# Will this change to a Trainium2 kernel pass its check?

The kernel runs 3 model parts in a row (beit, dsv2, gptneo) on the 8 cores of one Trainium2 chip. It is written with Tile and Bass and kept as a source tree under src/, which a build step joins into one file. The check builds it, runs it in the instruction-level simulator with the race detector on, and compares the outputs with a reference. The source before the change passes.

## The change

~~~diff
--- a/src/beit/attention.py
+++ b/src/beit/attention.py
@@ -6,23 +6,25 @@
 def run(env, t):
     nc, sb = env.nc, env.sb
     here, start, pT = slice(t * 128, (t + 1) * 128), 384 - 128 * t, sb[f"beit.pT{t % 2}"]
-    turned = env.ps.take(TURN, (HEADS, TT, 128), BF)
+    lanes = [slice(h * DH, (h + 1) * DH) for h in range(HEADS)]
+    ps, inverse = [sb[f"beit.p{(2 * t + h) % 4}"] for h in range(HEADS)], []
     for h in range(HEADS):
-        lanes = slice(h * DH, (h + 1) * DH)
         s = env.ps.take(WIDE, (T,))
         accumulate(nc, s[:], [
             (env.k["flip"], sb["beit.bias"][:, h, start : start + T]),
-            (sb["beit.qT"][lanes, here], sb["beit.kT"][lanes, :]),
+            (sb["beit.qT"][lanes[h], here], sb["beit.kT"][lanes[h], :]),
         ])
-        p = sb[f"beit.p{(2 * t + h) % 4}"]
-        softmax.rows(env, p[:], s[:])
+        inverse.append(softmax.weights(env, ps[h][:], s[:]))
+    yield
+    turned = env.ps.take(TURN, (HEADS, TT, 128), BF)
+    for h in range(HEADS):
         for r in range(TT):
-            nc.tensor.transpose(turned[:, h, r, :], p[:, r * 128 : (r + 1) * 128], env.k["eye"])
+            nc.tensor.transpose(turned[:, h, r, :], ps[h][:, r * 128 : (r + 1) * 128], env.k["eye"])
         nc.scalar.copy(pT[:, h], turned[:, h])
+    yield
     mix = env.ps.take(SMALL, (128,))
     for h in range(HEADS):
-        lanes = slice(h * DH, (h + 1) * DH)
-        accumulate(nc, mix[lanes, :], [(sb["beit.v"][:, r, lanes], pT[:, h, r, :]) for r in range(TT)])
-    nc.vector.tensor_scalar(sb["beit.mixT"][:, t, :], mix[:], env.vec("beit.b_v"), None, ALU.add)
-    env.ex.swap(sb["beit.mix_all"][:, t], sb["beit.mixT"][:, t, :], "R p (S c) -> S p R c")
+        accumulate(nc, mix[:, lanes[h]], [(pT[:, h, r, :], sb["beit.v"][:, r, lanes[h]]) for r in range(TT)])
+        nc.vector.tensor_scalar(sb["beit.mix"][:, t, lanes[h]], mix[:, lanes[h]], inverse[h], None, ALU.mult)
+    env.ex.swap(sb["beit.mix_all"][:, t], sb["beit.mix"][:, t], "R (S t) c -> S (R t) c")
 
--- a/src/beit/config.py
+++ b/src/beit/config.py
@@ -9,13 +9,13 @@
 ORDER = (1, 2, 3, 0)
 SPEC = {
     "beit_w_q": (None, WAY8), "beit_w_k": (None, WAY8), "beit_w_v": (None, WAY8),
-    "beit_b_q": (WAY8,), "beit_b_k": (WAY8,), "beit_b_v": (WAY8,), "beit_pos_bias": (WAY8, None),
+    "beit_b_q": (WAY8,), "beit_b_k": (WAY8,), "beit_pos_bias": (WAY8, None),
     "beit_w_up": (None, WAY8), "beit_b_up": (WAY8,), "beit_w_down": (WAY8, None),
 }
 VECTORS = [
     *((n, f"beit_{n}", KT) for n in ("g_a", "b_a")),
-    *((n, f"beit_{n}", 1) for n in ("b_q", "b_k", "b_v")),
-    *((n, f"beit_{n}", KT) for n in ("b_o", "ls_a", "g_m", "b_m", "b_down", "ls_m")),
+    *((n, f"beit_{n}", 1) for n in ("b_q", "b_k")),
+    *((n, f"beit_{n}", KT) for n in ("b_v", "b_o", "ls_a", "g_m", "b_m", "b_down", "ls_m")),
     ("b_up", "beit_b_up", MT),
 ]
 
--- a/src/beit/ffn.py
+++ b/src/beit/ffn.py
@@ -2,6 +2,10 @@
 from src.common.banks import WIDE
 from src.common.matmul import accumulate
 from src.common.types import ACT
+def run(env, t):
+    up(env, t)
+    yield
+    down(env, t)
 def up(env, t):
     nc, sb, hid = env.nc, env.sb, env.sb[f"beit.hid{t % 2}"]
     acts = sb["beit.h2T_all"][:, t]
--- a/src/beit/finish.py
+++ b/src/beit/finish.py
@@ -8,6 +8,7 @@
     y = env.small.tile([128, KT, SHARE], F32, name="y")
     nc.vector.tensor_tensor(y[:], ps[:], env.vec.spread("beit.ls_m", SHARE), ALU.mult)
     nc.vector.tensor_tensor(sb["beit.yT"][:, t], y[:], sb["beit.base_m"][:, t], ALU.add)
+    yield
 def output(env):
     nc, sb = env.nc, env.sb
     flat, rows = sb["beit.y_flat"], sb["beit.y_rows"]
--- a/src/beit/plan.py
+++ b/src/beit/plan.py
@@ -17,7 +17,7 @@
     Buf("beit.bias", (HEADS, SPAN), BF, "start", "beit.attention"),
     *(Buf(f"beit.p{i}", (T,), BF, "beit.attention", "beit.attention") for i in range(4)),
     *(Buf(f"beit.pT{i}", (HEADS, TT, 128), BF, "beit.attention", "beit.attention") for i in range(2)),
-    Buf("beit.mixT", (TT, 128), BF, "beit.attention", "beit.attention"),
+    Buf("beit.mix", (TT, 128), BF, "beit.attention", "beit.attention"),
     Buf("beit.w_o", (8, D), BF, "start", "beit.ffn"),
     Buf("beit.x2T", (TT, KT, SHARE), F32, "beit.attention", "beit.ffn"),
     Buf("beit.base_m", (TT, KT, SHARE), F32, "beit.attention", "beit.ffn"),
@@ -29,7 +29,7 @@
     Buf("beit.yT", (TT, KT, SHARE), BF, "beit.ffn", "beit.output"),
     Buf("beit.y_flat", (KT, OWN), BF, "beit.output", "beit.output"),
     Buf("beit.y_rows", (D,), BF, "beit.output", "beit.output", OWN),
-    Buf("beit.mix_all", (TT, 8, SHARE), BF, "beit.qkv", "beit.ffn"),
+    Buf("beit.mix_all", (TT, 128), BF, "beit.qkv", "beit.ffn"),
     Buf("beit.h2T_all", (TT, 8, KT, SHARE), BF, "beit.qkv", "beit.ffn"),
     Buf("beit.parts", (TT, D), BF, "beit.qkv", "beit.ffn"),
 ]
--- a/src/beit/project.py
+++ b/src/beit/project.py
@@ -2,21 +2,27 @@
 from src.common import norms
 from src.common.banks import SMALL
 from src.common.matmul import accumulate
-from src.common.types import ALU, BF, SHARE
+from src.common.types import ALU, BF, F32, SHARE
 def run(env, t):
     nc, sb = env.nc, env.sb
     x2, own = sb["beit.x2T"][:, t], slice(t * SHARE, (t + 1) * SHARE)
     spread = lambda name: env.vec.spread(f"beit.{name}", SHARE)
+    turned = env.ps.take(SMALL, (8, SHARE), BF)
+    nc.tensor.transpose(turned[:], sb["beit.mix_all"][:, t], env.k["eye"])
+    mix = env.small.tile([128, 8, SHARE], BF, name="mixT")
+    nc.vector.tensor_tensor(mix[:], turned[:], spread("b_v"), ALU.add)
+    yield
     ps = env.ps.take(SMALL, (KT, SHARE))
     for m in range(KT):
-        accumulate(nc, ps[:, m, :], [(sb["beit.w_o"][:, r, m * 128 : (m + 1) * 128], sb["beit.mix_all"][:, t, r, :]) for r in range(8)])
+        accumulate(nc, ps[:, m, :], [(sb["beit.w_o"][:, r, m * 128 : (m + 1) * 128], mix[:, r, :]) for r in range(8)])
     nc.vector.tensor_tensor(x2, ps[:], spread("ls_a"), ALU.mult)
     nc.vector.tensor_tensor(x2, x2, sb["beit.base_a"][:, :, own], ALU.add)
     rounded = env.small.tile([128, KT, SHARE], BF, name="rounded")
     nc.scalar.copy(rounded[:], x2)
-    norms.columns_layer_norm(env, sb["beit.h2T"][:, t], x2, rounded[:], D, EPS, spread("g_m"), spread("b_m"))
+    yield
+    yield from norms.columns_layer_norm(env, sb["beit.h2T"][:, t], x2, rounded[:], D, EPS, spread("g_m"), spread("b_m"))
     env.ex.gather(sb["beit.h2T_all"][:, t], sb["beit.h2T"][:, t], "R p j t -> S p R j t")
-    base = sb["beit.base_m"][:, t]
-    nc.gpsimd.tensor_tensor(base, spread("b_down"), spread("ls_m"), ALU.mult)
-    nc.gpsimd.tensor_tensor(base, base, x2, ALU.add)
+    both = env.small.tile([128, KT], F32, name="bias_scale")
+    nc.vector.tensor_tensor(both[:], env.vec("beit.b_down"), env.vec("beit.ls_m"), ALU.mult)
+    nc.vector.tensor_tensor(sb["beit.base_m"][:, t], x2, both[:].unsqueeze(2).to_broadcast([128, KT, SHARE]), ALU.add)
 
--- a/src/common/norms.py
+++ b/src/common/norms.py
@@ -21,23 +21,23 @@
     _, blocks, n = x.shape
     ps = env.ps.take(SMALL, (n,))
     accumulate(env.nc, ps[:], [(env.k["ones"], x[:, j, :]) for j in range(blocks)])
-    return ps
+    return ps[:]
 def squares(env, x):
     sq = env.small.tile([128, *x.shape[1:]], BF, name="squares")
     env.nc.scalar.activation(sq[:], x, ACT.Square)
     return sq[:]
 def load_tables(env):
     env.nc.scalar.preload_act_table_set("natural_log_exp_and_others")
-def columns_rms(env, x, count, eps):
-    return rsqrt(env, column_sums(env, squares(env, x))[:], x.shape[2:], 1.0 / count, eps)
 def columns_layer_norm(env, out, x, bf, count, eps, gain, bias):
     nc, (_, blocks, n) = env.nc, x.shape
     over = lambda t: t[:].unsqueeze(1).to_broadcast([128, blocks, n])
     mean = env.small.tile([128, n], F32, name="mean")
-    nc.vector.tensor_scalar(mean[:], column_sums(env, bf)[:], 1.0 / count, None, ALU.mult)
+    nc.vector.tensor_scalar(mean[:], column_sums(env, bf), 1.0 / count, None, ALU.mult)
     c = env.small.tile([128, blocks, n], F32, name="centered")
     nc.vector.tensor_tensor(c[:], x, over(mean), ALU.subtract)
-    rstd = columns_rms(env, c[:], count, eps)
+    sq = squares(env, c[:])
+    yield
+    rstd = rsqrt(env, column_sums(env, sq), (n,), 1.0 / count, eps)
     nc.vector.tensor_tensor(c[:], c[:], over(rstd), ALU.mult)
     nc.vector.tensor_tensor(c[:], c[:], gain, ALU.mult)
     nc.vector.tensor_tensor(out, c[:], bias, ALU.add)
--- /dev/null
+++ b/src/common/order.py
@@ -0,0 +1,19 @@
+def run(*threads):
+    for thread in threads:
+        for _ in thread:
+            pass
+def pipeline(threads, lag=1):
+    active, threads, step = [], list(threads), 0
+    while active or threads:
+        if threads and step % lag == 0:
+            active.insert(0, threads.pop(0))
+        active = [t for t in active if next(t, active) is not active]
+        step += 1
+def weave(*threads):
+    active = list(threads)
+    while active:
+        active = [t for t in active if next(t, active) is not active]
+def chain(*threads):
+    for thread in threads:
+        yield from thread
+
--- a/src/common/softmax.py
+++ b/src/common/softmax.py
@@ -1,5 +1,5 @@
 from src.common.types import ACT, ALU, AX, F32
-def rows(env, out, s, scale=1.0):
+def weights(env, out, s, scale=1.0):
     nc, n = env.nc, s.shape[0]
     top = env.small.tile([128, 1], F32, name="top")
     nc.vector.tensor_reduce(top[:n], s, axis=AX.X, op=ALU.max, negate=True)
@@ -11,5 +11,8 @@
     nc.scalar.activation(out, s, ACT.Exp, bias=top[:n], scale=scale, accum_out=total[:n])
     inverse = env.small.tile([128, 1], F32, name="inverse")
     nc.vector.reciprocal(inverse[:n], total[:n])
-    nc.vector.tensor_scalar(out, out, inverse[:n], None, ALU.mult)
+    return inverse[:n]
+def rows(env, out, s, scale=1.0):
+    inverse = weights(env, out, s, scale)
+    env.nc.vector.tensor_scalar(out, out, inverse, None, ALU.mult)
 
--- a/src/dsv2/attention.py
+++ b/src/dsv2/attention.py
@@ -6,18 +6,21 @@
 def run(env, a):
     nc, sb, pT = env.nc, env.sb, env.sb[f"dsv2.pT{a % 2}"]
     here, n = slice(a * 128, (a + 1) * 128), (a + 1) * 128
-    turned = env.ps.take(TURN, (HEADS, TT, 128), BF)
+    ps = [sb[f"dsv2.p{h}"] for h in range(HEADS)]
     for h in range(HEADS):
         lanes = slice(h * ROPE, (h + 1) * ROPE)
         s = env.ps.take(WIDE, (T,))
         nc.tensor.matmul(s[:, :n], lhsT=sb["dsv2.qT"][:, h, here], rhs=sb["dsv2.kT"][:, h, :n], start=True, stop=False)
         nc.tensor.matmul(s[:, :n], lhsT=sb["dsv2.q_rotT"][lanes, here], rhs=sb["dsv2.k_rotT"][lanes, :n], start=False, stop=False)
         nc.tensor.matmul(s[:, here], lhsT=env.k["eye"], rhs=env.k["mask"], start=False, stop=True)
-        p = sb[f"dsv2.p{h}"]
-        softmax.rows(env, p[:, :n], s[:, :n], SCALE)
+        softmax.rows(env, ps[h][:, :n], s[:, :n], SCALE)
+    yield
+    turned = env.ps.take(TURN, (HEADS, TT, 128), BF)
+    for h in range(HEADS):
         for r in range(a + 1):
-            nc.tensor.transpose(turned[:, h, r, :], p[:, r * 128 : (r + 1) * 128], env.k["eye"])
+            nc.tensor.transpose(turned[:, h, r, :], ps[h][:, r * 128 : (r + 1) * 128], env.k["eye"])
         env.evac.copy(pT[:, h, : a + 1], turned[:, h, : a + 1])
+    yield
     mix = env.ps.take(SMALL, (HEADS, 128))
     for h in range(HEADS):
         accumulate(nc, mix[:, h, :], [(sb["dsv2.v"][:, r, h * 128 : (h + 1) * 128], pT[:, h, r, :]) for r in range(a + 1)])
--- a/src/dsv2/experts.py
+++ b/src/dsv2/experts.py
@@ -17,6 +17,7 @@
             weight = sb["dsv2.gate" if cols.stop <= EXPERT else "dsv2.gate_mixed"]
             nc.vector.tensor_tensor(silu[:n], silu[:n], weight[:n, here], ALU.mult)
         nc.vector.tensor_tensor(sb[f"dsv2.hid{a % 2}"][:n, m, :], ps[:n, 1, :], silu[:n], ALU.mult)
+        yield
 def down(env, a):
     nc, sb = env.nc, env.sb
     part, hid, w = sb[f"dsv2.part{a % 2}"], sb[f"dsv2.hid{a % 2}"], sb["dsv2.w_down"]
@@ -24,6 +25,7 @@
         ps = env.ps.take(WIDE, (512,))
         accumulate(nc, ps[:], [(hid[:n, m, :], w[:n, m, c : c + 512]) for m, n in enumerate(SIZES)])
         env.evac.copy(part[:, c : c + 512], ps[:])
+        yield
     if a == TT - 1:
         env.ex.gather(sb["neo.x_parts"][:], part[128 - SHARE :, :], "R t n -> S (R t) n")
     env.ex.swap(sb["dsv2.parts"][:, a], part[:], "R (S t) n -> S (R t) n")
--- a/src/dsv2/finish.py
+++ b/src/dsv2/finish.py
@@ -7,6 +7,7 @@
     ps = reduce.columns(env, sb["dsv2.parts"][:, a], KT)
     nc.vector.tensor_tensor(y, ps[:], sb["dsv2.x2T"][:, a], ALU.add)
     rows = sb["dsv2.y_rows"]
+    yield
     for c in range(0, KT, 8):
         turned = env.ps.take(TURN, (1024,), BF, SHARE)
         for j in range(8):
--- a/src/dsv2/hand.py
+++ b/src/dsv2/hand.py
@@ -1,5 +1,5 @@
 from src.common import norms
-from src.common.banks import SMALL
+from src.common.banks import SMALL, TURN
 from src.common.matmul import accumulate
 from src.common.types import ALU, BF, F32, SHARE
 from src.dsv2.config import EPS, HALF, KH, KL, LORA, ROPE
@@ -14,17 +14,21 @@
     for half in (0, 1):
         gain = env.vec("dsv2.g_a")[:, half * KH : (half + 1) * KH].unsqueeze(2).to_broadcast([128, KH, SHARE])
         nc.vector.tensor_tensor(h[:, half], y, gain, ALU.mult)
-    ps = env.ps.take(SMALL, (KL + 1, SHARE))
+    squares = norms.squares(env, y)
+    yield
+    ps = env.ps.take(TURN, (KL + 1, SHARE))
     product = lambda out, cols: accumulate(nc, out, [(w[:, half, j, cols], h[:, half, j, :]) for half in (0, 1) for j in range(KH)])
     for m in range(KL):
         product(ps[:, m, :], slice(m * 128, (m + 1) * 128))
     product(ps[:ROPE, KEY, :], slice(LORA, LORA + ROPE))
     v = env.small.tile([128, 2, SHARE], F32, name="both_v")
-    nc.vector.tensor_scalar(v[:, 0], norms.column_sums(env, norms.squares(env, y))[:], 1.0 / HALF, EPS, ALU.mult, ALU.add)
+    nc.vector.tensor_scalar(v[:, 0], norms.column_sums(env, squares), 1.0 / HALF, EPS, ALU.mult, ALU.add)
+    squares = norms.squares(env, ps[:, :KL])
     key = env.small.tile([128, SHARE], BF, name="key")
     nc.vector.tensor_copy(key[:ROPE], ps[:ROPE, KEY, :])
+    yield
     mean = env.small.tile([128, SHARE], F32, name="mean_lat")
-    nc.vector.tensor_scalar(mean[:], norms.column_sums(env, norms.squares(env, ps[:, :KL]))[:], 1.0 / LORA, None, ALU.mult)
+    nc.vector.tensor_scalar(mean[:], norms.column_sums(env, squares), 1.0 / LORA, None, ALU.mult)
     nc.vector.scalar_tensor_tensor(v[:, 1], v[:, 0], EPS, mean[:], ALU.mult, ALU.add)
     r = norms.rsqrt(env, v[:], (2, SHARE))
     lat = env.small.tile([128, KL, SHARE], F32, name="lat")
--- a/src/dsv2/lift.py
+++ b/src/dsv2/lift.py
@@ -8,6 +8,7 @@
     w = sb["dsv2.w_lift"][:].rearrange("p j (h c) -> p j h c", h=HEADS)
     nc.vector.tensor_copy(flat[:].rearrange("p j (r t) -> p r j t", r=8), lat[:, :, :KL, :])
     nc.scalar.copy(sb["dsv2.k_rotT"][:, here].rearrange("p (r t) -> p r t", r=8), lat[:, :, KEY, :])
+    yield
     ps = env.ps.take(WIDE, (HEADS, 128))
     for h in range(HEADS):
         accumulate(nc, ps[:, h, :], [(w[:, j, h, :DV], flat[:, j, :]) for j in range(KL)])
--- a/src/dsv2/project.py
+++ b/src/dsv2/project.py
@@ -4,6 +4,7 @@
 from src.common.types import ALU, BF, F32, SHARE
 from src.dsv2.config import D, EPS, HEADS, KH, KT, TT
 def run(env, a):
+    yield
     nc, sb, part = env.nc, env.sb, env.sb[f"dsv2.part{a % 2}"]
     for c in range(0, D, 512):
         ps = env.ps.take(WIDE, (512,))
@@ -17,7 +18,9 @@
     halves = lambda ap: ap.rearrange("p (h j) t -> p h j t", h=2)
     y = sb["beit.yT"][:, a + 1].unsqueeze(1).to_broadcast([128, 2, KH, SHARE])
     nc.vector.tensor_tensor(halves(x2), halves(ps[:]), y, ALU.add)
-    r = norms.columns_rms(env, x2, D, EPS)
+    squares = norms.squares(env, x2)
+    yield
+    r = norms.rsqrt(env, norms.column_sums(env, squares), (SHARE,), 1.0 / D, EPS)
     nc.vector.tensor_tensor(h[:], x2, r[:].unsqueeze(1).to_broadcast([128, KT, SHARE]), ALU.mult)
     nc.vector.tensor_tensor(sb["dsv2.h2T"][:, a], h[:], env.vec.spread("dsv2.g_m", SHARE), ALU.mult)
     env.ex.gather(sb["dsv2.h2T_all"][:, a], sb["dsv2.h2T"][:, a], "R p j t -> S p R j t")
--- a/src/dsv2/query.py
+++ b/src/dsv2/query.py
@@ -12,6 +12,7 @@
     parts = sb["dsv2.latT"][:, a]
     nc.vector.tensor_tensor(norm[:].rearrange("p (r t) -> p r t", r=8), parts[:, :, NORM, :], parts[:, :, NORM + 1, :], ALU.add)
     nc.vector.tensor_tensor(raw[:], ps[:, HEADS, :], norm[:], ALU.mult)
+    yield
     turned = env.ps.take(SMALL, (128,))
     nc.tensor.matmul(turned[:], lhsT=env.k["turn"], rhs=raw[:], start=True, stop=True)
     nc.vector.tensor_tensor(sb["dsv2.qT"][:, :, here], ps[:, :HEADS, :], norm[:].unsqueeze(1).to_broadcast([128, HEADS, 128]), ALU.mult)
--- a/src/gptneo/attention.py
+++ b/src/gptneo/attention.py
@@ -11,17 +11,20 @@
         nc.tensor.matmul(sT[:, i : i + 1], lhsT=sb["neo.kT"][:, h, b, :], rhs=q[:, i : i + 1], start=True, stop=True)
     nc.vector.tensor_tensor(sb["neo.qk"][:], q[:], kv[:, 0, :], ALU.mult)
     nc.vector.tensor_copy(sb["neo.s"][:], sT[:])
+    yield
     s = env.ps.take(SMALL, (PAST + 1,), rows=PAIRS)
     nc.tensor.transpose(s[:, :PAST], sb["neo.s"][:], env.k.eye32)
     nc.tensor.matmul(s[:, PAST:], lhsT=sb["neo.qk"][:], rhs=env.k.ones32, start=True, stop=True)
     p = sb["neo.p"]
     softmax.rows(env, p[:], s[:], SCALE)
     nc.vector.tensor_scalar(sb["neo.p_new"][:], env.k["eye"][:PAIRS, :PAIRS], p[:, PAST:], None, ALU.mult)
+    yield
     pT = env.ps.take(SMALL, (2, PAIRS))
     nc.tensor.transpose(pT[:, 0, :], p[:, :PAST], env.k.eye32[:PAIRS, :PAIRS])
     nc.tensor.matmul(pT[:, 1, :], lhsT=env.k["ones"][:PAIRS, :], rhs=sb["neo.p_new"][:], start=True, stop=True)
     nc.vector.tensor_copy(sb["neo.pT"][:], pT[:, 0, :])
     nc.vector.tensor_tensor(sb["neo.new"][:], pT[:, 1, :], kv[:, 1, :], ALU.mult)
+    yield
     mix = env.ps.take(SMALL, (PAIRS,))
     for h, b, i in pairs:
         nc.tensor.matmul(mix[:, i : i + 1], lhsT=sb["neo.v_past"][:, b, h, :], rhs=sb["neo.pT"][:, i : i + 1], start=True, stop=True)
--- a/src/gptneo/finish.py
+++ b/src/gptneo/finish.py
@@ -9,9 +9,11 @@
         turned = env.ps.take(TURN, (1024,), BF, B)
         for j in range(8):
             nc.tensor.transpose(turned[:, j * 128 : (j + 1) * 128], sb["neo.xT"][:, c + j, :], env.k["eye"])
+        yield
         nc.vector.tensor_tensor(sb["neo.base"][:, cols], turned[:], sb["neo.b_o"][:, cols], ALU.add)
 def run(env):
     nc, sb = env.nc, env.sb
+    yield
     for c in range(0, D, 512):
         cols = slice(c, c + 512)
         ps = env.ps.take(WIDE, (512,), rows=B)
--- a/src/gptneo/norm.py
+++ b/src/gptneo/norm.py
@@ -6,5 +6,6 @@
     env.vec.turn("neo")
     ps = reduce.columns(env, sb["neo.x_parts"], KT)
     nc.vector.tensor_tensor(x[:], ps[:], sb["neo.res"][:, 7], ALU.add)
-    norms.columns_layer_norm(env, sb["neo.hT"][:], x[:], x[:], D, EPS, env.vec.spread("neo.g_a", B), env.vec.spread("neo.b_a", B))
+    yield
+    yield from norms.columns_layer_norm(env, sb["neo.hT"][:], x[:], x[:], D, EPS, env.vec.spread("neo.g_a", B), env.vec.spread("neo.b_a", B))
 
--- a/src/gptneo/plan.py
+++ b/src/gptneo/plan.py
@@ -9,7 +9,7 @@
     Buf("neo.kT", (HEADS, B, PAST), BF, "neo.cache", "neo.attention"),
     *(Buf(f"neo.w_{n}", (KT, HEADS * DH), BF, "dsv2.experts", "neo.attention") for n in "qkv"),
     Buf("neo.v_past", (B, HEADS, DH), BF, "dsv2.experts", "neo.attention"),
-    Buf("neo.w_o", (HEADS, D), BF, "dsv2.experts", "neo.attention"),
+    Buf("neo.w_o", (HEADS, D), BF, "neo.attention", "neo.attention"),
     Buf("neo.b_o", (D,), BF, "dsv2.experts", "end", B),
     Buf("neo.xT", (KT, B), BF, "dsv2.experts", "neo.attention"),
     Buf("neo.hT", (KT, B), BF, "dsv2.experts", "neo.attention"),
--- a/src/gptneo/project.py
+++ b/src/gptneo/project.py
@@ -6,6 +6,7 @@
     for c in range(0, D, 512):
         ps = env.ps.take(WIDE, (512,), rows=B)
         accumulate(nc, ps[:], [(sb["neo.mixT"][:, h * B : (h + 1) * B], sb["neo.w_o"][:, h, c : c + 512]) for h in range(HEADS)])
+        yield
         env.evac.copy(part[:, c : c + 512], ps[:])
     env.ex.gather(sb["neo.parts"][:], part[:], "R t n -> S (R t) n")
 
--- a/src/gptneo/qkv.py
+++ b/src/gptneo/qkv.py
@@ -8,6 +8,7 @@
         for h in range(HEADS):
             cols = slice(h * 128, (h + 1) * 128)
             accumulate(nc, ps[:, i, h * B : (h + 1) * B], [(sb[f"neo.w_{n}"][:, j, cols], sb["neo.hT"][:, j, :]) for j in range(KT)])
+        yield
     nc.vector.tensor_copy(sb["neo.q"][:], ps[:, 0, :])
     nc.scalar.copy(sb["neo.kv"][:], ps[:, 1:, :])
 
--- a/src/schedule.py
+++ b/src/schedule.py
@@ -5,8 +5,11 @@
 from src.beit import plan as beit_plan
 from src.beit import project as beit_project
 from src.beit import qkv as beit_qkv
+from src.beit.config import ORDER
 from src.common import norms
-from src.common.types import BF
+from src.common.order import chain, pipeline, weave
+from src.common.order import run as run_all
+from src.common.types import BF, ENG
 from src.dsv2 import attention as dsv2_attention
 from src.dsv2 import experts as dsv2_experts
 from src.dsv2 import finish as dsv2_finish
@@ -37,53 +40,46 @@
     env.phase("beit.qkv")
     with env.ex.open("beit", [env.sb[n] for n in (*beit_plan.LANDING, *dsv2_plan.HANDED)], 18):
         beit_qkv.run(env)
-        env.tc.no_sync_barrier()
         env.phase("beit.attention")
-        A, P, U, D, F = beit_attention.run, beit_project.run, beit_ffn.up, beit_ffn.down, beit_finish.run
-        steps = [(A, 1), (A, 2), (P, 1), (A, 3), (P, 2), (A, 0), (P, 3)]
-        for stage, t in steps:
-            stage(env, t)
-        env.tc.no_sync_barrier()
+        pipeline([beit_attention.run(env, t) for t in ORDER])
+        pipeline([beit_project.run(env, t) for t in ORDER], lag=2)
         env.phase("dsv2.fold")
         env.vec.turn("dsv2")
         dsv2_fold.tables(env)
         dsv2_fold.run(env)
         env.phase("beit.ffn")
-        H = lambda env, t: dsv2_hand.run(env, t - 1)
-        steps = [(U, 1), (D, 1), (P, 0), (U, 2), (D, 2), (U, 3), (F, 1), (H, 1), (D, 3), (U, 0), (F, 2), (H, 2), (D, 0), (F, 3), (H, 3), (F, 0)]
-        for stage, t in steps:
-            stage(env, t)
+        U = lambda t: beit_ffn.run(env, t)
+        H = lambda t: chain(beit_finish.run(env, t), dsv2_hand.run(env, t - 1))
+        run_all(U(1), U(2), U(3))
+        weave(H(1), U(0))
+        pipeline([H(2), H(3), beit_finish.run(env, 0)], lag=3)
 def second_half(env):
     env.phase("dsv2.attention")
     env.landing["beit_rows"] = env.nc.dram_tensor("beit_rows", [8, 64, 1024], BF)
     env.landing["dsv2_rows"] = env.nc.dram_tensor("dsv2_rows", [3, 8, 16, 2048], BF)
     landing = [*(env.sb[n] for n in (*dsv2_plan.LANDING, *neo_plan.LANDING)), *env.landing.values()]
     with env.ex.open("dsv2", landing, 16):
-        Q, L, A, P, N = dsv2_query.run, dsv2_lift.run, dsv2_attention.run, dsv2_project.run, dsv2_project.norm
-        steps = [(Q, 0), (L, 0), (A, 0), (P, 0), (Q, 1), (L, 1), (A, 1), (P, 1), (N, 0), (Q, 2), (L, 2), (A, 2), (P, 2), (N, 1), (N, 2)]
-        for stage, a in steps:
-            stage(env, a)
+        block = lambda a: chain(*(stage(env, a) for stage in (dsv2_query.run, dsv2_lift.run, dsv2_attention.run, dsv2_project.run)))
+        N = lambda a: dsv2_project.norm(env, a)
+        run_all(block(0))
+        weave(block(1), chain(block(2)))
+        run_all(N(0), N(1), N(2))
         env.phase("beit.output")
         beit_finish.output(env)
         env.phase("neo.cache")
         neo_cache.run(env)
         env.phase("dsv2.experts")
-        U, D, F = dsv2_experts.up, dsv2_experts.down, dsv2_finish.run
-        U(env, 0), D(env, 0), U(env, 2), D(env, 2)
-        F(env, 0)
-        U(env, 1, range(0, 4))
-        neo_norm.run(env)
-        U(env, 1, range(4, 7))
+        U = lambda a, *columns: dsv2_experts.up(env, a, *columns)
+        D, F = (lambda a: dsv2_experts.down(env, a)), (lambda a: dsv2_finish.run(env, a))
+        run_all(U(0), D(0), U(2), D(2))
+        weave(F(0), U(1, range(0, 4)))
+        run_all(neo_norm.run(env))
+        run_all(U(1, range(4, 7)))
         env.phase("neo.attention")
-        neo_qkv.run(env)
-        F(env, 2)
-        neo_attention.run(env)
-        neo_project.run(env)
-        D(env, 1)
-        neo_finish.base(env)
-        neo_finish.run(env)
-        F(env, 1)
+        run_all(neo_qkv.run(env), F(2), neo_attention.run(env), neo_project.run(env), D(1))
+        run_all(neo_finish.base(env), neo_finish.run(env), F(1))
 def run(env):
-    first_half(env)
-    second_half(env)
+    with env.tc.manual_schedule(engines={ENG.PE}):
+        first_half(env)
+        second_half(env)
 
~~~

## Review

The change turns stages into generators, drops two barriers, moves the beit bias and exchange layout, and wraps both halves in a manual schedule for the PE engine. Which files make up src/, and where do the allocator, the exchange and the PSUM banks likely sit?

~~~text
$ wc -l src/*
    1 src/NAME
   27 src/beit/attention.py
   20 src/beit/config.py
   18 src/beit/ffn.py
   22 src/beit/finish.py
   23 src/beit/norm.py
   54 src/beit/plan.py
   21 src/beit/project.py
   17 src/beit/qkv.py
  206 src/build.py
   45 src/common/arena.py
   14 src/common/banks.py
   33 src/common/consts.py
   15 src/common/env.py
   17 src/common/evac.py
   25 src/common/exchange.py
    4 src/common/matmul.py
   43 src/common/norms.py
    7 src/common/reduce.py
   14 src/common/softmax.py
   26 src/common/stream.py
   12 src/common/types.py
   34 src/common/vectors.py
   24 src/dsv2/attention.py
   16 src/dsv2/config.py
   29 src/dsv2/experts.py
   17 src/dsv2/finish.py
   30 src/dsv2/fold.py
   45 src/dsv2/hand.py
   17 src/dsv2/lift.py
   74 src/dsv2/plan.py
   27 src/dsv2/project.py
   20 src/dsv2/query.py
   28 src/gptneo/attention.py
   11 src/gptneo/cache.py
   10 src/gptneo/config.py
   20 src/gptneo/finish.py
    9 src/gptneo/norm.py
   44 src/gptneo/plan.py
   10 src/gptneo/project.py
   12 src/gptneo/qkv.py
   30 src/main.py
   88 src/schedule.py
 1259 total
~~~

The listing shows src/common/arena.py, src/common/exchange.py and src/common/banks.py as the places for memory, exchange and PSUM, and src/schedule.py with 88 lines as the order. What is the old order of stages and which phases bound the buffers?

~~~text
$ cat -n src/schedule.py | sed -n '20,88p'
20	from src.gptneo import cache as neo_cache
21	from src.gptneo import finish as neo_finish
22	from src.gptneo import norm as neo_norm
23	from src.gptneo import plan as neo_plan
24	from src.gptneo import project as neo_project
25	from src.gptneo import qkv as neo_qkv
26	PHASES = [
27	    "start", "beit.norm", "beit.qkv", "beit.attention", "dsv2.fold", "beit.ffn", "dsv2.attention", "beit.output",
28	    "neo.cache", "dsv2.experts", "neo.attention", "end",
29	]
30	def first_half(env):
31	    env.phase("start")
32	    env.load_own([*beit_plan.own_loads(env), *dsv2_plan.own_loads(env)])
33	    norms.load_tables(env)
34	    env.phase("beit.norm")
35	    beit_norm.run(env)
36	    beit_norm.own(env)
37	    env.phase("beit.qkv")
38	    with env.ex.open("beit", [env.sb[n] for n in (*beit_plan.LANDING, *dsv2_plan.HANDED)], 18):
39	        beit_qkv.run(env)
40	        env.tc.no_sync_barrier()
41	        env.phase("beit.attention")
42	        A, P, U, D, F = beit_attention.run, beit_project.run, beit_ffn.up, beit_ffn.down, beit_finish.run
43	        steps = [(A, 1), (A, 2), (P, 1), (A, 3), (P, 2), (A, 0), (P, 3)]
44	        for stage, t in steps:
45	            stage(env, t)
46	        env.tc.no_sync_barrier()
47	        env.phase("dsv2.fold")
48	        env.vec.turn("dsv2")
49	        dsv2_fold.tables(env)
50	        dsv2_fold.run(env)
51	        env.phase("beit.ffn")
52	        H = lambda env, t: dsv2_hand.run(env, t - 1)
53	        steps = [(U, 1), (D, 1), (P, 0), (U, 2), (D, 2), (U, 3), (F, 1), (H, 1), (D, 3), (U, 0), (F, 2), (H, 2), (D, 0), (F, 3), (H, 3), (F, 0)]
54	        for stage, t in steps:
55	            stage(env, t)
56	def second_half(env):
57	    env.phase("dsv2.attention")
58	    env.landing["beit_rows"] = env.nc.dram_tensor("beit_rows", [8, 64, 1024], BF)
59	    env.landing["dsv2_rows"] = env.nc.dram_tensor("dsv2_rows", [3, 8, 16, 2048], BF)
60	    landing = [*(env.sb[n] for n in (*dsv2_plan.LANDING, *neo_plan.LANDING)), *env.landing.values()]
61	    with env.ex.open("dsv2", landing, 16):
62	        Q, L, A, P, N = dsv2_query.run, dsv2_lift.run, dsv2_attention.run, dsv2_project.run, dsv2_project.norm
63	        steps = [(Q, 0), (L, 0), (A, 0), (P, 0), (Q, 1), (L, 1), (A, 1), (P, 1), (N, 0), (Q, 2), (L, 2), (A, 2), (P, 2), (N, 1), (N, 2)]
64	        for stage, a in steps:
65	            stage(env, a)
66	        env.phase("beit.output")
67	        beit_finish.output(env)
68	        env.phase("neo.cache")
69	        neo_cache.run(env)
70	        env.phase("dsv2.experts")
71	        U, D, F = dsv2_experts.up, dsv2_experts.down, dsv2_finish.run
72	        U(env, 0), D(env, 0), U(env, 2), D(env, 2)
73	        F(env, 0)
74	        U(env, 1, range(0, 4))
75	        neo_norm.run(env)
76	        U(env, 1, range(4, 7))
77	        env.phase("neo.attention")
78	        neo_qkv.run(env)
79	        F(env, 2)
80	        neo_attention.run(env)
81	        neo_project.run(env)
82	        D(env, 1)
83	        neo_finish.base(env)
84	        neo_finish.run(env)
85	        F(env, 1)
86	def run(env):
87	    first_half(env)
88	    second_half(env)
~~~

src/schedule.py has both barriers at lines 40 and 46, which the change drops. Hazards now named: PSUM slot cycles under the manual PE order, send counts of 18 and 16, and dropped barriers. How does src/main.py make the pools?

~~~text
$ grep -rnE . src/main.py
1:from contextlib import ExitStack
2:from src import schedule
3:from src.beit import config as beit_config
4:from src.beit import plan as beit_plan
5:from src.common import consts
6:from src.common.arena import Arena
7:from src.common.banks import Banks
8:from src.common.env import Env
9:from src.common.evac import Evac
10:from src.common.exchange import Exchange
11:from src.common.stream import Stream
12:from src.common.vectors import Vectors
13:from src.dsv2 import config as dsv2_config
14:from src.dsv2 import plan as dsv2_plan
15:from src.gptneo import config as neo_config
16:from src.gptneo import plan as neo_plan
17:def input_shard_spec():
18:    return {**beit_config.SPEC, **dsv2_config.SPEC, **neo_config.SPEC}
19:def tile_stack_beit_dsv2_gptneo_kernel(tc, ins, outs):
20:    bufs = [*consts.BUFS, *beit_plan.BUFS, *dsv2_plan.BUFS, *neo_plan.BUFS]
21:    with ExitStack() as stack:
22:        env = Env(tc, ins, outs)
23:        env.sb = Arena(stack.enter_context(tc.sbuf_pool(name="arena", bufs=1)), bufs, schedule.PHASES)
24:        env.small = stack.enter_context(tc.sbuf_pool(name="small", bufs=2))
25:        env.ps = Banks(stack.enter_context(tc.psum_pool(name="banks", bufs=1)))
26:        env.ex, env.evac = Exchange(tc), Evac(tc.nc)
27:        env.vec = Vectors(env, {"beit": beit_config.VECTORS, "dsv2": dsv2_config.VECTORS, "neo": neo_config.VECTORS})
28:        env.stream = Stream(env, [*beit_plan.loads(env), *dsv2_plan.loads(env), *neo_plan.loads(env)])
29:        env.k = consts.Consts(tc.nc, env.sb)
30:        schedule.run(env)
~~~

src/main.py line 24 gives the pool small two buffers per tag. Attention now holds "inverse" tiles over two yields while later threads allocate more. How many banks does each PSUM ring in src/common/banks.py get?

~~~text
$ grep -rnE . src/common/banks.py
1:from src.common.types import F32, P
2:BANK = 2048
3:WIDE = (0, 1, 2)
4:TURN = (3, 4)
5:SMALL = (5, 6, 7)
6:class Banks:
7:    def __init__(self, pool):
8:        self.pool, self.count, self.turn = pool, 0, {}
9:    def take(self, ring, shape, dtype=F32, rows=P):
10:        i = self.turn.get(ring, 0)
11:        self.turn[ring] = (i + 1) % len(ring)
12:        self.count += 1
13:        label = f"bank{ring[i]}_{self.count}"
14:        return self.pool.tile([rows, *shape], dtype, name=label, tag=label, offset=ring[i] * BANK)
~~~

src/common/banks.py lines 3 to 14 give every take its own tag at a fixed offset. How do dsv2 buffers span the phases in src/dsv2/plan.py?

~~~text
$ cat -n src/dsv2/plan.py | sed -n '1,74p'
1	from src.common import vectors
2	from src.common.arena import Buf
3	from src.common.stream import Load
4	from src.common.types import BF, F32, SHARE
5	from src.dsv2.hand import BLOCKS
6	from src.dsv2.config import D, EXPERT, HEADS, HID, KH, KL, KT, KVW, LIFTW, MT, OWN, QW, SHARED, T, TT, VECTORS
7	BUFS = [
8	    *vectors.bufs("dsv2", VECTORS, "dsv2.experts"),
9	    Buf("dsv2.w_q", (2, KH, QW), BF, "start", "dsv2.fold"),
10	    Buf("dsv2.w_kv", (2, KH, KVW), BF, "start", "beit.ffn"),
11	    Buf("dsv2.wf_q", (KH, QW), BF, "dsv2.fold", "dsv2.attention"),
12	    *(Buf(f"dsv2.{n}", (TT, 32), BF, "start", "dsv2.fold") for n in ("cos", "sin")),
13	    *(Buf(f"dsv2.{n}_own", (32,), BF, "start", "dsv2.fold", OWN) for n in ("cos", "sin")),
14	    Buf("dsv2.wide", (TT, 128), BF, "dsv2.fold", "dsv2.fold"),
15	    *(Buf(f"dsv2.{n}T", (T,), BF, "dsv2.fold", "dsv2.attention") for n in ("cos", "sin")),
16	    *(Buf(f"dsv2.{n}_ownT", (OWN,), BF, "dsv2.fold", "beit.ffn") for n in ("cos", "sin")),
17	    Buf("dsv2.latT_own", (TT, BLOCKS, SHARE), BF, "beit.ffn", "dsv2.attention"),
18	    Buf("dsv2.qT", (HEADS, T), BF, "dsv2.attention", "dsv2.attention"),
19	    Buf("dsv2.q_raw", (128,), BF, "dsv2.attention", "dsv2.attention"),
20	    Buf("dsv2.q_norm", (128,), F32, "dsv2.attention", "dsv2.attention"),
21	    Buf("dsv2.q_sin", (128,), F32, "dsv2.attention", "dsv2.attention"),
22	    Buf("dsv2.q_rotT", (T,), BF, "dsv2.attention", "dsv2.attention"),
23	    Buf("dsv2.w_lift", (KL, LIFTW), BF, "start", "dsv2.attention"),
24	    Buf("dsv2.lat_flat", (KL, 128), BF, "dsv2.attention", "dsv2.attention"),
25	    Buf("dsv2.kT", (HEADS, T), BF, "dsv2.attention", "dsv2.attention"),
26	    Buf("dsv2.k_rotT", (T,), BF, "dsv2.attention", "dsv2.attention"),
27	    Buf("dsv2.v", (TT, 256), BF, "dsv2.attention", "dsv2.attention"),
28	    *(Buf(f"dsv2.p{i}", (T,), BF, "dsv2.attention", "dsv2.attention") for i in range(2)),
29	    *(Buf(f"dsv2.pT{i}", (HEADS, TT, 128), BF, "dsv2.attention", "dsv2.attention") for i in range(2)),
30	    Buf("dsv2.mixT", (TT, HEADS, 128), BF, "dsv2.attention", "dsv2.attention"),
31	    Buf("dsv2.w_o", (2, D), BF, "start", "dsv2.attention"),
32	    *(Buf(f"dsv2.part{i}", (D,), BF, "dsv2.attention", "neo.attention") for i in range(2)),
33	    Buf("dsv2.x2T", (TT, KT, SHARE), F32, "dsv2.attention", "end"),
34	    Buf("dsv2.h2T", (TT, KT, SHARE), BF, "dsv2.attention", "dsv2.experts"),
35	    Buf("dsv2.gate", (T,), BF, "start", "dsv2.experts"),
36	    Buf("dsv2.gate_mixed", (T,), BF, "start", "dsv2.experts"),
37	    Buf("dsv2.w_gate", (KT, HID), BF, "beit.attention", "dsv2.experts"),
38	    Buf("dsv2.w_up", (KT, HID), BF, "beit.ffn", "dsv2.experts"),
39	    *(Buf(f"dsv2.silu{i}", (128,), BF, "dsv2.experts", "neo.attention") for i in range(3)),
40	    *(Buf(f"dsv2.hid{i}", (MT, 128), BF, "dsv2.experts", "neo.attention") for i in range(2)),
41	    Buf("dsv2.w_down", (MT, D), BF, "dsv2.attention", "neo.attention"),
42	    Buf("dsv2.yT", (TT, KT, SHARE), BF, "dsv2.experts", "end"),
43	    Buf("dsv2.y_rows", (D,), BF, "dsv2.experts", "end", SHARE),
44	    Buf("dsv2.hT", (TT, 8, KH, SHARE), BF, "beit.qkv", "dsv2.attention"),
45	    Buf("dsv2.latT", (TT, 8, BLOCKS, SHARE), BF, "beit.qkv", "dsv2.attention"),
46	    Buf("dsv2.parts", (TT, D), BF, "dsv2.attention", "end"),
47	    Buf("dsv2.h2T_all", (TT, 8, KT, SHARE), BF, "dsv2.attention", "dsv2.experts"),
48	]
49	HANDED = ("dsv2.hT", "dsv2.latT")
50	LANDING = ("dsv2.parts", "dsv2.h2T_all")
51	def loads(env):
52	    ins = env.ins
53	    whole = lambda tile: tile[:]
54	    blocks = lambda ap: ap.rearrange("(j p) n -> p j n", p=128)
55	    halves = lambda ap: ap.rearrange("(h j p) n -> p h j n", h=2, p=128)
56	    out = vectors.loads("dsv2", VECTORS, ins)
57	    out += [Load(f"dsv2.{n}", whole, ins[f"dsv2_{n}"][:, :].rearrange("(a p) c -> p a c", p=128)) for n in ("cos", "sin")]
58	    out += [Load(f"dsv2.w_{n}", lambda tile, h=h: tile[:, h], halves(ins[f"dsv2_w_{n}"][:, :])[:, h]) for n in ("kv", "q") for h in (0, 1)]
59	    out.append(Load("dsv2.w_lift", whole, blocks(ins["dsv2_w_lift"][:, :])))
60	    out.append(Load("dsv2.w_o", whole, blocks(ins["dsv2_w_o"][:, :])))
61	    gates = ins["dsv2_gates"][:, :].rearrange("t x -> (t x)")
62	    out.append(Load("dsv2.gate", whole, gates.partition_broadcast(128)))
63	    out.append(Load("dsv2.gate_mixed", lambda tile: tile[:64, :], gates.partition_broadcast(64)))
64	    for n, shared in (("gate", "sg"), ("up", "su")):
65	        out.append(Load(f"dsv2.w_{n}", lambda tile: tile[:, :, :EXPERT], blocks(ins[f"dsv2_w_{n}"][0])))
66	        out.append(Load(f"dsv2.w_{n}", lambda tile: tile[:, :, EXPERT:], blocks(ins[f"dsv2_w_{shared}"][:, :])))
67	    down, shared, full = ins["dsv2_w_down"][0], ins["dsv2_w_sd"][:, :], EXPERT // 128
68	    out.append(Load("dsv2.w_down", lambda tile: tile[:, :full, :], blocks(down[: full * 128])))
69	    out.append(Load("dsv2.w_down", lambda tile: tile[:64, full, :], down[full * 128 :]))
70	    out.append(Load("dsv2.w_down", lambda tile: tile[64:, full, :], shared[:64]))
71	    out.append(Load("dsv2.w_down", lambda tile: tile[: SHARED - 64, full + 1, :], shared[64:]))
72	    return out
73	def own_loads(env):
74	    return [(f"dsv2.{n}_own", TT, env.ins[f"dsv2_{n}"][:, :].rearrange("(a s t) c -> s a t c", a=TT, s=8)) for n in ("cos", "sin")]
~~~

src/dsv2/plan.py lines 19 to 28 give q_raw, q_norm, lat_flat, p0 and p1 one buffer each, while weave steps blocks 1 and 2 in turn. Does src/dsv2/query.py write q_raw before its new yield and read it after?

~~~text
$ grep -rnE . src/dsv2/query.py
1:from src.common.banks import SMALL, WIDE
2:from src.common.matmul import accumulate
3:from src.common.types import ALU
4:from src.dsv2.config import HEADS, KH
5:from src.dsv2.hand import NORM
6:def run(env, a):
7:    nc, sb, w = env.nc, env.sb, env.sb["dsv2.wf_q"]
8:    here, acts, raw, norm = slice(a * 128, (a + 1) * 128), sb["dsv2.hT"][:, a], sb["dsv2.q_raw"], sb["dsv2.q_norm"]
9:    ps = env.ps.take(WIDE, (HEADS + 1, 128))
10:    for m in (HEADS, 0, 1):
11:        accumulate(nc, ps[:, m, :], [(w[:, j, m * 128 : (m + 1) * 128], acts[:, :, j, :]) for j in range(KH)])
12:    parts = sb["dsv2.latT"][:, a]
13:    nc.vector.tensor_tensor(norm[:].rearrange("p (r t) -> p r t", r=8), parts[:, :, NORM, :], parts[:, :, NORM + 1, :], ALU.add)
14:    nc.vector.tensor_tensor(raw[:], ps[:, HEADS, :], norm[:], ALU.mult)
15:    turned = env.ps.take(SMALL, (128,))
16:    nc.tensor.matmul(turned[:], lhsT=env.k["turn"], rhs=raw[:], start=True, stop=True)
17:    nc.vector.tensor_tensor(sb["dsv2.qT"][:, :, here], ps[:, :HEADS, :], norm[:].unsqueeze(1).to_broadcast([128, HEADS, 128]), ALU.mult)
18:    nc.vector.tensor_tensor(raw[:], raw[:], sb["dsv2.cosT"][:, here], ALU.mult)
19:    nc.vector.tensor_tensor(sb["dsv2.q_sin"][:], turned[:], sb["dsv2.sinT"][:, here], ALU.mult)
20:    nc.vector.tensor_tensor(sb["dsv2.q_rotT"][:, here], sb["dsv2.q_sin"][:], raw[:], ALU.add)
~~~

src/dsv2/query.py lines 8, 14 and 16 to 20 showed q_raw written before the new yield and read after it. Is dsv2.lat_flat in src/dsv2/lift.py written before the new yield and read after it, and which PSUM rings does the stage take?

~~~text
$ grep -rnE . src/dsv2/lift.py
1:from src.common.banks import WIDE
2:from src.common.matmul import accumulate
3:from src.dsv2.config import DV, HEADS, KL
4:from src.dsv2.hand import KEY
5:def run(env, a):
6:    nc, sb, flat = env.nc, env.sb, env.sb["dsv2.lat_flat"]
7:    here, lat = slice(a * 128, (a + 1) * 128), sb["dsv2.latT"][:, a]
8:    w = sb["dsv2.w_lift"][:].rearrange("p j (h c) -> p j h c", h=HEADS)
9:    nc.vector.tensor_copy(flat[:].rearrange("p j (r t) -> p r j t", r=8), lat[:, :, :KL, :])
10:    nc.scalar.copy(sb["dsv2.k_rotT"][:, here].rearrange("p (r t) -> p r t", r=8), lat[:, :, KEY, :])
11:    ps = env.ps.take(WIDE, (HEADS, 128))
12:    for h in range(HEADS):
13:        accumulate(nc, ps[:, h, :], [(w[:, j, h, :DV], flat[:, j, :]) for j in range(KL)])
14:    env.evac.copy(sb["dsv2.kT"][:, :, here], ps[:])
15:    ps = env.ps.take(WIDE, (HEADS * DV,))
16:    accumulate(nc, ps[:], [(flat[:, j, :], w[:, j, :, DV:]) for j in range(KL)])
17:    env.evac.copy(sb["dsv2.v"][:, a, :], ps[:])
~~~

src/dsv2/lift.py lines 6, 9 and 13 showed the same of lat_flat. Does src/common/arena.py return one cached tile per name, so that two blocks that ask for dsv2.p0 or dsv2.q_raw meet in the same bytes?

~~~text
$ cat -n src/common/arena.py | sed -n '34,45p'
34	class Arena:
35	    def __init__(self, pool, bufs, stages):
36	        self.pool, self.bufs, self.made = pool, {b.name: b for b in bufs}, {}
37	        self.offsets, self.used = place(bufs, stages)
38	        self.at, self.now = {name: i for i, name in enumerate(stages)}, 0
39	    def __getitem__(self, name):
40	        b = self.bufs[name]
41	        assert self.at[b.first] <= self.now <= self.at[b.last], f"{name} used outside {b.first}..{b.last}"
42	        if name not in self.made:
43	            label = name.replace(".", "_")
44	            self.made[name] = self.pool.tile([b.rows, *b.shape], b.dtype, name=label, tag=label, offset=self.offsets[name])
45	        return self.made[name]
~~~

src/dsv2/query.py lines 8, 14, 16 to 20, src/dsv2/lift.py lines 6, 9 and 13, and src/common/arena.py lines 42 to 45 showed one tile per name, rewritten by block 2 before block 1 reads it. Which lines in src/ send on the exchange or take PSUM banks, for counts and slot cycles?

~~~text
$ grep -rnE 'env\.ex\.|ps\.take|reduce\.columns\(' src
src/gptneo/norm.py:7:    ps = reduce.columns(env, sb["neo.x_parts"], KT)
src/gptneo/project.py:7:        ps = env.ps.take(WIDE, (512,), rows=B)
src/gptneo/project.py:10:    env.ex.gather(sb["neo.parts"][:], part[:], "R t n -> S (R t) n")
src/gptneo/finish.py:9:        turned = env.ps.take(TURN, (1024,), BF, B)
src/gptneo/finish.py:17:        ps = env.ps.take(WIDE, (512,), rows=B)
src/gptneo/attention.py:9:    sT = env.ps.take(SMALL, (PAIRS,))
src/gptneo/attention.py:14:    s = env.ps.take(SMALL, (PAST + 1,), rows=PAIRS)
src/gptneo/attention.py:20:    pT = env.ps.take(SMALL, (2, PAIRS))
src/gptneo/attention.py:25:    mix = env.ps.take(SMALL, (PAIRS,))
src/gptneo/cache.py:8:            ps = env.ps.take(TURN, (8, PAST), BF)
src/gptneo/qkv.py:6:    ps = env.ps.take(SMALL, (3, PAIRS))
src/schedule.py:38:    with env.ex.open("beit", [env.sb[n] for n in (*beit_plan.LANDING, *dsv2_plan.HANDED)], 18):
src/schedule.py:61:    with env.ex.open("dsv2", landing, 16):
src/common/reduce.py:4:    ps = env.ps.take(SMALL, (blocks, SHARE))
src/common/vectors.py:25:        ps = env.ps.take(TURN, (n,), BF)
src/common/norms.py:22:    ps = env.ps.take(SMALL, (n,))
src/beit/norm.py:12:        ps = env.ps.take(WIDE, (T,), BF)
src/beit/norm.py:18:    ps = env.ps.take(TURN, (KT, OWN), BF)
src/beit/project.py:10:    ps = env.ps.take(SMALL, (KT, SHARE))
src/beit/project.py:18:    env.ex.gather(sb["beit.h2T_all"][:, t], sb["beit.h2T"][:, t], "R p j t -> S p R j t")
src/beit/finish.py:7:    ps = reduce.columns(env, sb["beit.parts"][:, t], KT)
src/beit/finish.py:15:    ps = env.ps.take(TURN, (D,), BF, OWN)
src/beit/finish.py:20:    env.ex.gather(every[:, :, :], rows[:], "R q n -> S R q n")
src/beit/attention.py:9:    turned = env.ps.take(TURN, (HEADS, TT, 128), BF)
src/beit/attention.py:12:        s = env.ps.take(WIDE, (T,))
src/beit/attention.py:22:    mix = env.ps.take(SMALL, (128,))
src/beit/attention.py:27:    env.ex.swap(sb["beit.mix_all"][:, t], sb["beit.mixT"][:, t, :], "R p (S c) -> S p R c")
src/beit/ffn.py:8:    ps = env.ps.take(WIDE, (MT, 128))
src/beit/ffn.py:15:        ps = env.ps.take(WIDE, (512,))
src/beit/ffn.py:18:    env.ex.swap(sb["beit.parts"][:, t], part[:, t], "R (S t) n -> S (R t) n")
src/beit/qkv.py:8:        ps = env.ps.take(WIDE, (T,))
src/beit/qkv.py:14:    ps = env.ps.take(WIDE, (TT, 128))
src/dsv2/experts.py:11:        ps = env.ps.take(WIDE, (2, 128))
src/dsv2/experts.py:24:        ps = env.ps.take(WIDE, (512,))
src/dsv2/experts.py:28:        env.ex.gather(sb["neo.x_parts"][:], part[128 - SHARE :, :], "R t n -> S (R t) n")
src/dsv2/experts.py:29:    env.ex.swap(sb["dsv2.parts"][:, a], part[:], "R (S t) n -> S (R t) n")
src/dsv2/query.py:9:    ps = env.ps.take(WIDE, (HEADS + 1, 128))
src/dsv2/query.py:15:    turned = env.ps.take(SMALL, (128,))
src/dsv2/hand.py:12:    env.ex.gather(sb["dsv2.hT"][:, a], y, "R p j t -> S p R j t")
src/dsv2/hand.py:17:    ps = env.ps.take(SMALL, (KL + 1, SHARE))
(57 lines in all)
~~~

What does src/dsv2/hand.py hold across its two new yields, in PSUM and in the pool small?

~~~text
$ cat -n src/dsv2/hand.py | sed -n '1,45p'
1	from src.common import norms
2	from src.common.banks import SMALL
3	from src.common.matmul import accumulate
4	from src.common.types import ALU, BF, F32, SHARE
5	from src.dsv2.config import EPS, HALF, KH, KL, LORA, ROPE
6	KEY, NORM = KL, KL + 1
7	BLOCKS = KL + 3
8	def run(env, a):
9	    nc, sb, w = env.nc, env.sb, env.sb["dsv2.w_kv"]
10	    y, out = sb["beit.yT"][:, a + 1], sb["dsv2.latT_own"][:, a]
11	    over = lambda t, n: t.unsqueeze(1).to_broadcast([128, n, SHARE])
12	    env.ex.gather(sb["dsv2.hT"][:, a], y, "R p j t -> S p R j t")
13	    h = env.small.tile([128, 2, KH, SHARE], BF, name="gained")
14	    for half in (0, 1):
15	        gain = env.vec("dsv2.g_a")[:, half * KH : (half + 1) * KH].unsqueeze(2).to_broadcast([128, KH, SHARE])
16	        nc.vector.tensor_tensor(h[:, half], y, gain, ALU.mult)
17	    ps = env.ps.take(SMALL, (KL + 1, SHARE))
18	    product = lambda out, cols: accumulate(nc, out, [(w[:, half, j, cols], h[:, half, j, :]) for half in (0, 1) for j in range(KH)])
19	    for m in range(KL):
20	        product(ps[:, m, :], slice(m * 128, (m + 1) * 128))
21	    product(ps[:ROPE, KEY, :], slice(LORA, LORA + ROPE))
22	    v = env.small.tile([128, 2, SHARE], F32, name="both_v")
23	    nc.vector.tensor_scalar(v[:, 0], norms.column_sums(env, norms.squares(env, y))[:], 1.0 / HALF, EPS, ALU.mult, ALU.add)
24	    key = env.small.tile([128, SHARE], BF, name="key")
25	    nc.vector.tensor_copy(key[:ROPE], ps[:ROPE, KEY, :])
26	    mean = env.small.tile([128, SHARE], F32, name="mean_lat")
27	    nc.vector.tensor_scalar(mean[:], norms.column_sums(env, norms.squares(env, ps[:, :KL]))[:], 1.0 / LORA, None, ALU.mult)
28	    nc.vector.scalar_tensor_tensor(v[:, 1], v[:, 0], EPS, mean[:], ALU.mult, ALU.add)
29	    r = norms.rsqrt(env, v[:], (2, SHARE))
30	    lat = env.small.tile([128, KL, SHARE], F32, name="lat")
31	    nc.vector.tensor_tensor(lat[:], ps[:, :KL], over(r[:, 1], KL), ALU.mult)
32	    nc.vector.tensor_tensor(out[:, :KL], lat[:], env.vec.spread("dsv2.g_c", SHARE), ALU.mult)
33	    turn_key(env, out[:, KEY], key, r[:, 0], a)
34	    nc.vector.tensor_copy(out[:, NORM], r[:, 0])
35	    nc.vector.tensor_tensor(out[:, NORM + 1], r[:, 0], out[:, NORM], ALU.subtract)
36	    env.ex.gather(sb["dsv2.latT"][:, a], out, "R p j t -> S p R j t")
37	def turn_key(env, out, key, r, a):
38	    nc, own = env.nc, slice(a * SHARE, (a + 1) * SHARE)
39	    ps = env.ps.take(SMALL, (2, SHARE))
40	    turn = env.small.tile([128, 2, SHARE], F32, name="turn")
41	    for i, (table, angles) in enumerate((("twin", "cos"), ("twin_turn", "sin"))):
42	        nc.tensor.matmul(ps[:, i, :], lhsT=env.k[table][:ROPE], rhs=key[:ROPE], start=True, stop=True)
43	        nc.vector.tensor_tensor(turn[:, i], ps[:, i], env.sb[f"dsv2.{angles}_ownT"][:, own], ALU.mult)
44	    nc.vector.tensor_tensor(turn[:, 0], turn[:, 0], turn[:, 1], ALU.add)
45	    nc.vector.tensor_tensor(out, turn[:, 0], r, ALU.mult)
~~~

src/dsv2/hand.py holds one PSUM tile over its later yield, and the exchange counts stay as they were. How does src/dsv2/attention.py before the change order the writes and reads of p0 and p1 across blocks, and what follows the transposes?

~~~text
$ cat -n src/dsv2/attention.py | sed -n '1,24p'
1	from src.common import softmax
2	from src.common.banks import SMALL, TURN, WIDE
3	from src.common.matmul import accumulate
4	from src.common.types import BF
5	from src.dsv2.config import HEADS, ROPE, SCALE, T, TT
6	def run(env, a):
7	    nc, sb, pT = env.nc, env.sb, env.sb[f"dsv2.pT{a % 2}"]
8	    here, n = slice(a * 128, (a + 1) * 128), (a + 1) * 128
9	    turned = env.ps.take(TURN, (HEADS, TT, 128), BF)
10	    for h in range(HEADS):
11	        lanes = slice(h * ROPE, (h + 1) * ROPE)
12	        s = env.ps.take(WIDE, (T,))
13	        nc.tensor.matmul(s[:, :n], lhsT=sb["dsv2.qT"][:, h, here], rhs=sb["dsv2.kT"][:, h, :n], start=True, stop=False)
14	        nc.tensor.matmul(s[:, :n], lhsT=sb["dsv2.q_rotT"][lanes, here], rhs=sb["dsv2.k_rotT"][lanes, :n], start=False, stop=False)
15	        nc.tensor.matmul(s[:, here], lhsT=env.k["eye"], rhs=env.k["mask"], start=False, stop=True)
16	        p = sb[f"dsv2.p{h}"]
17	        softmax.rows(env, p[:, :n], s[:, :n], SCALE)
18	        for r in range(a + 1):
19	            nc.tensor.transpose(turned[:, h, r, :], p[:, r * 128 : (r + 1) * 128], env.k["eye"])
20	        env.evac.copy(pT[:, h, : a + 1], turned[:, h, : a + 1])
21	    mix = env.ps.take(SMALL, (HEADS, 128))
22	    for h in range(HEADS):
23	        accumulate(nc, mix[:, h, :], [(sb["dsv2.v"][:, r, h * 128 : (h + 1) * 128], pT[:, h, r, :]) for r in range(a + 1)])
24	    env.evac.copy(sb["dsv2.mixT"][:, a], mix[:])
~~~

src/dsv2/attention.py lines 16 to 20 confirmed that each block shares p0 and p1. Open is src/beit/project.py, whose new transpose writes a three-axis output from a two-axis input. The one-tile-per-name overlap between blocks 1 and 2 rests on printed lines. Does the check on the changed kernel report wrong outputs, or does something stop it before that?

## Verdict

1. The change makes stages generators and runs dsv2 blocks 1 and 2 under weave; before, query, lift and attention of block 1 ended before block 2 began.
2. Arena lines 42-45 return one tile per name; dsv2/plan.py lines 19-28 give q_raw, q_norm, lat_flat, p0 and p1 one buffer each.
3. Step 1: Q(1), then Q(2) write q_raw and q_norm; step 2: Q(1) reads block 2's values and multiplies q_raw in place. L(1), then L(2) fill lat_flat in step 2; L(1) multiplies block 2's latents in step 3. A(1), then A(2) fill p0 and p1 in step 3; A(1) transposes block 2's weights in step 4. Tile orders these in written order, so no race or deadlock follows: the outputs are wrong. The read columns are written (384 cover 256).
4. Beit attention holds inverse over two yields with two buffers per head pair. The next block's reciprocal waits for the mix; PE scores before that mix need only earlier exponentials, so likely no cycle.
5. PSUM: query holds a WIDE bank over one yield, but its last reader precedes the third later WIDE take; hand holds TURN, with two banks.
6. Sends: 4 swaps, 4 gathers, 4 parts, 6 hand sends make 18, unchanged.
7. Dropped barriers carried no data. Open: total memory, transpose shape acceptance.

Forecast: wrong values.

## The check

~~~text
tile_stack_beit_dsv2_gptneo.py: 42 modules, 1149 lines
Relative error of output 0 in the simulator: 3.434e-03
Relative error of output 1 in the simulator: 2.782e-01
Relative error of output 2 in the simulator: 2.595e-01
E   AssertionError: relative error 2.782092e-01 > 2e-2 in output 1
E   assert 0.2782091851667838 < 0.02
1 failed
~~~

## Finding the cause

The check fails on output 1 at 2.782e-01 and output 2 at 2.595e-01, with output 0 within tolerance, so the build and the race detector passed. Which lines of the changed src/ name the five single buffers q_raw, q_norm, lat_flat and p, and are there readers outside the three stages?

~~~text
$ grep -rnE 'q_raw|q_norm|q_sin|lat_flat|dsv2\.p\{|weave\(|dsv2\.pT' src
src/schedule.py:54:        weave(H(1), U(0))
src/schedule.py:65:        weave(block(1), chain(block(2)))
src/schedule.py:75:        weave(F(0), U(1, range(0, 4)))
src/common/order.py:12:def weave(*threads):
src/dsv2/query.py:8:    here, acts, raw, norm = slice(a * 128, (a + 1) * 128), sb["dsv2.hT"][:, a], sb["dsv2.q_raw"], sb["dsv2.q_norm"]
src/dsv2/query.py:20:    nc.vector.tensor_tensor(sb["dsv2.q_sin"][:], turned[:], sb["dsv2.sinT"][:, here], ALU.mult)
src/dsv2/query.py:21:    nc.vector.tensor_tensor(sb["dsv2.q_rotT"][:, here], sb["dsv2.q_sin"][:], raw[:], ALU.add)
src/dsv2/plan.py:19:    Buf("dsv2.q_raw", (128,), BF, "dsv2.attention", "dsv2.attention"),
src/dsv2/plan.py:20:    Buf("dsv2.q_norm", (128,), F32, "dsv2.attention", "dsv2.attention"),
src/dsv2/plan.py:21:    Buf("dsv2.q_sin", (128,), F32, "dsv2.attention", "dsv2.attention"),
src/dsv2/plan.py:24:    Buf("dsv2.lat_flat", (KL, 128), BF, "dsv2.attention", "dsv2.attention"),
src/dsv2/plan.py:28:    *(Buf(f"dsv2.p{i}", (T,), BF, "dsv2.attention", "dsv2.attention") for i in range(2)),
src/dsv2/plan.py:29:    *(Buf(f"dsv2.pT{i}", (HEADS, TT, 128), BF, "dsv2.attention", "dsv2.attention") for i in range(2)),
src/dsv2/lift.py:6:    nc, sb, flat = env.nc, env.sb, env.sb["dsv2.lat_flat"]
src/dsv2/attention.py:7:    nc, sb, pT = env.nc, env.sb, env.sb[f"dsv2.pT{a % 2}"]
src/dsv2/attention.py:9:    ps = [sb[f"dsv2.p{h}"] for h in range(HEADS)]
~~~

Where exactly does the new yield stand in the changed src/dsv2/query.py, relative to the write of q_raw and the later reads?

~~~text
$ cat -n src/dsv2/query.py | sed -n '1,21p'
1	from src.common.banks import SMALL, WIDE
2	from src.common.matmul import accumulate
3	from src.common.types import ALU
4	from src.dsv2.config import HEADS, KH
5	from src.dsv2.hand import NORM
6	def run(env, a):
7	    nc, sb, w = env.nc, env.sb, env.sb["dsv2.wf_q"]
8	    here, acts, raw, norm = slice(a * 128, (a + 1) * 128), sb["dsv2.hT"][:, a], sb["dsv2.q_raw"], sb["dsv2.q_norm"]
9	    ps = env.ps.take(WIDE, (HEADS + 1, 128))
10	    for m in (HEADS, 0, 1):
11	        accumulate(nc, ps[:, m, :], [(w[:, j, m * 128 : (m + 1) * 128], acts[:, :, j, :]) for j in range(KH)])
12	    parts = sb["dsv2.latT"][:, a]
13	    nc.vector.tensor_tensor(norm[:].rearrange("p (r t) -> p r t", r=8), parts[:, :, NORM, :], parts[:, :, NORM + 1, :], ALU.add)
14	    nc.vector.tensor_tensor(raw[:], ps[:, HEADS, :], norm[:], ALU.mult)
15	    yield
16	    turned = env.ps.take(SMALL, (128,))
17	    nc.tensor.matmul(turned[:], lhsT=env.k["turn"], rhs=raw[:], start=True, stop=True)
18	    nc.vector.tensor_tensor(sb["dsv2.qT"][:, :, here], ps[:, :HEADS, :], norm[:].unsqueeze(1).to_broadcast([128, HEADS, 128]), ALU.mult)
19	    nc.vector.tensor_tensor(raw[:], raw[:], sb["dsv2.cosT"][:, here], ALU.mult)
20	    nc.vector.tensor_tensor(sb["dsv2.q_sin"][:], turned[:], sb["dsv2.sinT"][:, here], ALU.mult)
21	    nc.vector.tensor_tensor(sb["dsv2.q_rotT"][:, here], sb["dsv2.q_sin"][:], raw[:], ALU.add)
~~~

Does src/dsv2/project.py hold anything else by one name across its yields that block 2 could overwrite before block 1 reads it?

~~~text
$ cat -n src/dsv2/project.py | sed -n '1,32p'
1	from src.common import norms, reduce
2	from src.common.banks import WIDE
3	from src.common.matmul import accumulate
4	from src.common.types import ALU, BF, F32, SHARE
5	from src.dsv2.config import D, EPS, HEADS, KH, KT, TT
6	def run(env, a):
7	    yield
8	    nc, sb, part = env.nc, env.sb, env.sb[f"dsv2.part{a % 2}"]
9	    for c in range(0, D, 512):
10	        ps = env.ps.take(WIDE, (512,))
11	        accumulate(nc, ps[:], [(sb["dsv2.mixT"][:, a, h, :], sb["dsv2.w_o"][:, h, c : c + 512]) for h in range(HEADS)])
12	        env.evac.copy(part[:, c : c + 512], ps[:])
13	    env.ex.swap(sb["dsv2.parts"][:, a], part[:], "R (S t) n -> S (R t) n")
14	def norm(env, a):
15	    nc, sb = env.nc, env.sb
16	    x2, h = sb["dsv2.x2T"][:, a], env.small.tile([128, KT, SHARE], F32, name="centered")
17	    ps = reduce.columns(env, sb["dsv2.parts"][:, a], KT)
18	    halves = lambda ap: ap.rearrange("p (h j) t -> p h j t", h=2)
19	    y = sb["beit.yT"][:, a + 1].unsqueeze(1).to_broadcast([128, 2, KH, SHARE])
20	    nc.vector.tensor_tensor(halves(x2), halves(ps[:]), y, ALU.add)
21	    squares = norms.squares(env, x2)
22	    yield
23	    r = norms.rsqrt(env, norms.column_sums(env, squares), (SHARE,), 1.0 / D, EPS)
24	    nc.vector.tensor_tensor(h[:], x2, r[:].unsqueeze(1).to_broadcast([128, KT, SHARE]), ALU.mult)
25	    nc.vector.tensor_tensor(sb["dsv2.h2T"][:, a], h[:], env.vec.spread("dsv2.g_m", SHARE), ALU.mult)
26	    env.ex.gather(sb["dsv2.h2T_all"][:, a], sb["dsv2.h2T"][:, a], "R p j t -> S p R j t")
27	    if a == TT - 1:
28	        rounded = env.small.tile([128, KT, SHARE], BF, name="rounded2")
29	        nc.scalar.copy(rounded[:], x2)
30	        env.ex.gather(sb["neo.res"][:], rounded[:], "R p j t -> S p R j t")
~~~

What does check.log report beside the relative errors, for example on memory used or on a warning of the build?

~~~text
$ grep -rnE '[Mm]emory|SBUF|sbuf|used|arena|[Ww]arning|Relative|output' check.log
3:INFO: coresim shared blob: 0.04GiB/core x 8 cores = 0.35GiB (poisoned at alloc) less 0.13GiB of inputs used in place; top mems: dsv2_w_up=0.00GiB, dsv2_w_gate=0.00GiB, dsv2_w_down=0.00GiB, dsv2_w_kv=0.00GiB, beit_w_o=0.00GiB, out_1=0.00GiB, dsv2_w_q=0.00GiB, dsv2_rows=0.00GiB; the run needs 0.3GiB (extra 0.0GiB), 0.3
15:INFO: coresim phase copy 0.1 GB of inputs into 8 cores (0.1 GB used in place): 0.02s wall, 0.05s cpu in this process
28:E   AssertionError: relative error 2.782092e-01 > 2e-2 in output 1
33:INFO     concourse:_compat.py:1108 coresim shared blob: 0.04GiB/core x 8 cores = 0.35GiB (poisoned at alloc) less 0.13GiB of inputs used in place; top mems: dsv2_w_up=0.00GiB, dsv2_w_gate=0.00GiB, dsv2_w_down=0.00GiB, dsv2_w_kv=0.00GiB, beit_w_o=0.00GiB, out_1=0.00GiB, dsv2_w_q=0.00GiB, dsv2_rows=0.00GiB; the run ne
37:INFO     concourse:_compat.py:1108 coresim phase copy 0.1 GB of inputs into 8 cores (0.1 GB used in place): 0.02s wall, 0.05s cpu in this process
~~~

The grep showed q_raw, q_norm, lat_flat and p used only in src/dsv2/query.py, lift.py and attention.py beside the plan; src/dsv2/project.py keeps part by parity, and check.log showed no arena figure. Does one copy of these buffers per parity of the block bring outputs 1 and 2 within 2e-2?

The message gives relative errors 2.782e-01 for output 1 and 2.595e-01 for output 2; output 0 is right. Line 65 of src/schedule.py, added by the change, weaves block(1) with block(2). Query writes q_raw and q_norm (lines 13 and 14), yields at line 15 and reads them at lines 17 to 21. By then block 2 has rewritten both, because src/common/arena.py keeps one tile per name. In the same way, block 2's lift refills lat_flat (line 9) before block 1 multiplies it, and block 2's softmax rewrites p0 and p1 before block 1 transposes them. Block 2's query then also reads the q_raw that block 1 multiplied in place at line 19. Tile keeps that written order, so wrong numbers follow without a race.

~~~diff
--- a/src/dsv2/attention.py
+++ b/src/dsv2/attention.py
@@ -6,7 +6,7 @@
 def run(env, a):
     nc, sb, pT = env.nc, env.sb, env.sb[f"dsv2.pT{a % 2}"]
     here, n = slice(a * 128, (a + 1) * 128), (a + 1) * 128
-    ps = [sb[f"dsv2.p{h}"] for h in range(HEADS)]
+    ps = [sb[f"dsv2.p{(2 * a + h) % 4}"] for h in range(HEADS)]
     for h in range(HEADS):
         lanes = slice(h * ROPE, (h + 1) * ROPE)
         s = env.ps.take(WIDE, (T,))
--- a/src/dsv2/lift.py
+++ b/src/dsv2/lift.py
@@ -3,7 +3,7 @@
 from src.dsv2.config import DV, HEADS, KL
 from src.dsv2.hand import KEY
 def run(env, a):
-    nc, sb, flat = env.nc, env.sb, env.sb["dsv2.lat_flat"]
+    nc, sb, flat = env.nc, env.sb, env.sb[f"dsv2.lat_flat{a % 2}"]
     here, lat = slice(a * 128, (a + 1) * 128), sb["dsv2.latT"][:, a]
     w = sb["dsv2.w_lift"][:].rearrange("p j (h c) -> p j h c", h=HEADS)
     nc.vector.tensor_copy(flat[:].rearrange("p j (r t) -> p r j t", r=8), lat[:, :, :KL, :])
--- a/src/dsv2/plan.py
+++ b/src/dsv2/plan.py
@@ -16,16 +16,16 @@
     *(Buf(f"dsv2.{n}_ownT", (OWN,), BF, "dsv2.fold", "beit.ffn") for n in ("cos", "sin")),
     Buf("dsv2.latT_own", (TT, BLOCKS, SHARE), BF, "beit.ffn", "dsv2.attention"),
     Buf("dsv2.qT", (HEADS, T), BF, "dsv2.attention", "dsv2.attention"),
-    Buf("dsv2.q_raw", (128,), BF, "dsv2.attention", "dsv2.attention"),
-    Buf("dsv2.q_norm", (128,), F32, "dsv2.attention", "dsv2.attention"),
+    *(Buf(f"dsv2.q_raw{i}", (128,), BF, "dsv2.attention", "dsv2.attention") for i in range(2)),
+    *(Buf(f"dsv2.q_norm{i}", (128,), F32, "dsv2.attention", "dsv2.attention") for i in range(2)),
     Buf("dsv2.q_sin", (128,), F32, "dsv2.attention", "dsv2.attention"),
     Buf("dsv2.q_rotT", (T,), BF, "dsv2.attention", "dsv2.attention"),
     Buf("dsv2.w_lift", (KL, LIFTW), BF, "start", "dsv2.attention"),
-    Buf("dsv2.lat_flat", (KL, 128), BF, "dsv2.attention", "dsv2.attention"),
+    *(Buf(f"dsv2.lat_flat{i}", (KL, 128), BF, "dsv2.attention", "dsv2.attention") for i in range(2)),
     Buf("dsv2.kT", (HEADS, T), BF, "dsv2.attention", "dsv2.attention"),
     Buf("dsv2.k_rotT", (T,), BF, "dsv2.attention", "dsv2.attention"),
     Buf("dsv2.v", (TT, 256), BF, "dsv2.attention", "dsv2.attention"),
-    *(Buf(f"dsv2.p{i}", (T,), BF, "dsv2.attention", "dsv2.attention") for i in range(2)),
+    *(Buf(f"dsv2.p{i}", (T,), BF, "dsv2.attention", "dsv2.attention") for i in range(4)),
     *(Buf(f"dsv2.pT{i}", (HEADS, TT, 128), BF, "dsv2.attention", "dsv2.attention") for i in range(2)),
     Buf("dsv2.mixT", (TT, HEADS, 128), BF, "dsv2.attention", "dsv2.attention"),
     Buf("dsv2.w_o", (2, D), BF, "start", "dsv2.attention"),
--- a/src/dsv2/query.py
+++ b/src/dsv2/query.py
@@ -5,7 +5,7 @@
 from src.dsv2.hand import NORM
 def run(env, a):
     nc, sb, w = env.nc, env.sb, env.sb["dsv2.wf_q"]
-    here, acts, raw, norm = slice(a * 128, (a + 1) * 128), sb["dsv2.hT"][:, a], sb["dsv2.q_raw"], sb["dsv2.q_norm"]
+    here, acts, raw, norm = slice(a * 128, (a + 1) * 128), sb["dsv2.hT"][:, a], sb[f"dsv2.q_raw{a % 2}"], sb[f"dsv2.q_norm{a % 2}"]
     ps = env.ps.take(WIDE, (HEADS + 1, 128))
     for m in (HEADS, 0, 1):
         accumulate(nc, ps[:, m, :], [(w[:, j, m * 128 : (m + 1) * 128], acts[:, :, j, :]) for j in range(KH)])
~~~

The kernel likely builds and passes: blocks 1 and 2 no longer share q_raw, q_norm, lat_flat or p, so the errors of outputs 1 and 2 likely fall under 2e-2. The remaining risk is that the extra bytes do not fit in the arena.

~~~text
tile_stack_beit_dsv2_gptneo.py: 42 modules, 1149 lines
Relative error of output 0 in the simulator: 3.434e-03
Relative error of output 1 in the simulator: 5.876e-03
Relative error of output 2 in the simulator: 6.497e-03
1 passed
~~~

The fix was run again with one part left out at a time (lines of the changed kernel):
- src/dsv2/attention.py:9: needed; without it: E   AssertionError: relative error 2.376200e-01 > 2e-2 in output 1
- src/dsv2/lift.py:6: needed; without it: E   KeyError: 'dsv2.lat_flat'
- src/dsv2/plan.py:19: needed; without it: E   KeyError: 'dsv2.q_raw0'
- src/dsv2/plan.py:24: needed; without it: E   KeyError: 'dsv2.lat_flat0'
- src/dsv2/plan.py:28: needed; without it: E   KeyError: 'dsv2.p2'
- src/dsv2/query.py:8: needed; without it: E   KeyError: 'dsv2.q_raw'

## Why

In src/schedule.py, weave steps dsv2 blocks 1 and 2 in turn, while src/common/arena.py returns one tile per name. Block 2 therefore wrote q_raw, q_norm, lat_flat, p0 and p1 before block 1 had read its own values there. The changed kernel gave relative errors of 2.782e-01 in output 1 and 2.595e-01 in output 2; with separate tiles for blocks 1 and 2 it passed. With the attention.py edit alone left out, output 1 was off by 2.376e-01, so sharing p0 and p1 is enough to fail. The trials without the query.py or lift.py edit ended in a KeyError, so the runs do not isolate q_raw, q_norm or lat_flat.

In these runs, the outputs held where each block read its values in these tiles before a later block wrote the same tile, and failed where that write came first.

Read before the verdict: src/schedule.py:20-88, src/dsv2/plan.py:1-74, src/common/arena.py:34-45, src/dsv2/hand.py:1-45, src/dsv2/attention.py:1-24.
